# Will this change to a Trainium2 kernel pass its check?

The kernel runs 3 model parts in a row (falcon3, mt5d, qwen306) on the 8 cores of one Trainium2 chip. It is written with Tile and Bass and kept as a source tree under src/, which a build step joins into one file. The check builds it, runs it in the instruction-level simulator with the race detector on, and compares the outputs with a reference. The source before the change passes.

## The change

~~~diff
--- a/src/common/stream.py
+++ b/src/common/stream.py
@@ -14,6 +14,10 @@
         return mark
     def hold(self, *marks):
         self.line.wait(*marks)
+    def hold_for(self, *tensors):
+        sp = self.line.eng
+        sp.keepalive_nop([sp.lower_ap(t[:]) for t in tensors])
+        self.k.section.uses(*tensors)
 class Batch:
     def __init__(self, k, name):
         self.k, self.count, self.tensors = k, Counter(k, name), {}
--- a/src/falcon3/load.py
+++ b/src/falcon3/load.py
@@ -28,9 +28,10 @@
 def wo(k):
     for h in range(2):
         paired(k, k.f.wo, "falcon3_w_o", 4 * h, 4 * h + 4)
-def gate_up(k, group):
+def gate_up(k, group, which="gate up"):
     p = k.f
-    p.ffn_in[group] = [paired(k, w, name, 2 * group, 2 * group + 2) for w, name in ((p.gate, "falcon3_w_gate"), (p.up, "falcon3_w_up"))]
+    for n in which.split():
+        p.ffn_in.setdefault(group, []).append(paired(k, getattr(p, n), "falcon3_w_" + n, 2 * group, 2 * group + 2))
 def down(k):
     src = k.ins["falcon3_w_down"].rearrange("(k p) n -> p k n", p=128)
     k.f.down_in = [k.w.load(k.f.down, k.f.down[:, j, :], src[:, j, :]) for j in range(8)]
--- a/src/mt5d/memory.py
+++ b/src/mt5d/memory.py
@@ -12,7 +12,7 @@
     k.section.uses(p.mem, p.memT, c.ident, k.bank[6], k.bank[7])
 def project(k, free):
     p = k.m
-    k.P.wait(*free)
+    k.P.wait(*free, *p.memT_in)
     b = k.bank[6]
     for m in range(3):
         for j in range(6):
--- a/src/mt5d/qkv.py
+++ b/src/mt5d/qkv.py
@@ -29,7 +29,7 @@
     p = k.m
     k.x.gather(p.k_all[:], p.k[:].rearrange("p i n -> p (i n)"), "R p f -> S p R f")
     for u in range(2):
-        k.x.gather(p.v_all[u][:], p.v[12 * u:12 * u + 12, :], "R p f -> S (R p) f")
+        k.x.gather(p.v_all[u][:], p.v[12 * u:12 * u + 12, :], "R p f -> S (R p) f", block=u == 1)
 def query(k, w, h, bank):
     p = k.m
     k.P.wait(h)
--- a/src/schedule.py
+++ b/src/schedule.py
@@ -10,6 +10,7 @@
 def tables(k, name):
     k.act.preload_act_table_set(name)
 def falcon3(k):
+    p = k.f
     with Section(k):
         tables(k, LN_EXP)
         k.rank = k.pe.partition_id()
@@ -22,6 +23,7 @@
         load.qkv(k)
         load.wo(k)
         load.gate_up(k, 0)
+        load.gate_up(k, 1, "gate")
         front.run(k)
         k.c.make_rest(k)
         attention.start(k)
@@ -32,68 +34,66 @@
     with Section(k):
         attention.second(k)
     attention.send(k, 1)
-    for t in range(2):
-        with Section(k):
-            wo.run(k, t)
-        wo.send(k, t)
+    with Section(k):
+        wo.run(k, 0)
+        k.w.hold_for(p.mix_all[1])
+        load.gate_up(k, 1, "up")
+    wo.send(k, 0)
+    with Section(k):
+        wo.run(k, 1)
+    wo.send(k, 1)
     with Section(k):
         wo.squares(k)
         wo.residual(k)
+        k.w.hold_for(p.x1_all[1])
+        load.gate_up(k, 2)
     wo.send_squares(k)
     wo.send_residual(k)
     with Section(k):
+        tables(k, SILU)
         ffn.start(k)
-        tables(k, SILU)
-        k.w.hold(k.f.started)
-        for group in (1, 2, 3):
-            load.gate_up(k, group)
+        load.gate_up(k, 3)
         load.down(k)
         m_load.first(k)
-        m_load.second(k)
         ffn.finish(k)
         down.first(k)
         down.product(k, (4, 5))
-        k.w.hold(k.f.ffn_done)
+        k.w.hold(p.ffn_done)
+        m_load.memory(k)
+        m_load.second(k)
         m_load.third(k)
-        m_load.memory(k)
     down.send(k, 0, 6)
 def mt5d(k):
     p = k.m
     with Section(k):
         tables(k, LN_EXP)
-        q_load.keys(k)
-        down.product(k, range(6, 11))
-        memory.turn(k)
+        down.product(k, range(6, 13))
         qkv.begin(k, reduce.add_up(k, 0, 6, 4, k.V))
         qkv.mask(k)
-        down.product(k, (11, 12))
+        down.product(k, (13,))
         h = p.norm.end(k.bank[5], p.h[:])
+        down.product(k, (14, 15))
+        free = qkv.keys_values(k, h)
         k.section.uses(p.h)
-        free = qkv.keys_values(k, h)
     qkv.send(k)
     with Section(k):
         qkv.query(k, p.wq, h, 4)
-        down.product(k, (13, 14, 15))
-    down.send(k, 6, 16, block=True)
-    with Section(k):
+        memory.turn(k)
         memory.project(k, free)
-        q_load.values(k)
-        q_load.front(k)
+        k.w.hold_for(p.v_all[1])
+        q_load.keys(k)
     memory.send(k)
-    memory.tail(k)
-    with Section(k):
-        b = reduce.add_up(k, 6, 16, 4, k.A)
-        reduce.rows(k, (0, 1), (b,))
-    reduce.send(k)
-    reduce.store(k)
+    down.send(k, 6, 16)
     with Section(k):
         m_attention.run(k)
         out.add_to_x(k, p.wo, 7)
         p.norm.begin(p.x[:], "mt5d_g_c", p.x_in)
         h = p.norm.end(k.bank[0], p.h[:])
         qkv.query(k, p.wcq, h, 1)
-        q_load.rest(k)
+    memory.tail(k)
     with Section(k):
+        q_load.front(k)
+        q_load.values(k)
         cross.run(k)
         out.add_to_x(k, p.wco, 1)
         p.norm.begin(p.x[:], "mt5d_g_m", p.x_in)
@@ -102,10 +102,15 @@
     k.x.gather(p.h_all[:], p.hn[:].rearrange("p i n -> p (i n)"), "R p f -> S p R f")
     with Section(k):
         tables(k, GELU)
-        k.turner.run(k, 8, (4, 5, 6, 7))
+        k.w.hold_for(p.h_all)
+        q_load.rest(k)
+        b = reduce.add_up(k, 6, 16, 4, k.A)
+        reduce.rows(k, (0, 1), (b,))
+        k.turner.run(k, 8, (5, 6, 7))
     with Section(k):
         m_ffn.run(k)
     m_ffn.send(k)
+    reduce.send(k)
 def qwen306(k):
     p = k.q
     with Section(k):
@@ -123,10 +128,10 @@
         q_attention.mixed(k, done)
         q_ffn.parts(k, p.wo, p.mix, 2, 2, p.part[0], p.mix_in)
     q_ffn.send(k, p.sum1, p.part[0])
+    reduce.store(k)
     with Section(k):
         m_reduce.run(k, (3, 4))
     m_reduce.send(k)
-    m_reduce.store(k)
     with Section(k):
         p.x_in = q_ffn.total(k, p.sum1, 5, p.x)
         p.norm.begin(p.x[:], "qwen306_g_m", p.x_in)
@@ -139,6 +144,7 @@
     with Section(k):
         y2 = q_ffn.total(k, p.sum2, 3, p.y2T)
         q_ffn.rows(k, y2, (5, 6))
+    m_reduce.store(k)
     q_ffn.store(k)
 def run(tc, ins, outs):
     k = Kernel(tc, ins, outs)
~~~

## Review

The diff reorders loads, sends and sections in src/schedule.py and adds hold_for. In what order does the unchanged schedule issue sections, sends and loads?

~~~text
$ cat -n src/schedule.py | sed -n '1,80p'
1	from src.common.consts import Consts
2	from src.common.exchange import Exchange
3	from src.common.kernel import Kernel
4	from src.common.lines import Section
5	from src.common.norms import Columns
6	from src.falcon3 import attention, down, ffn, front, load, plan, reduce, wo
7	from src.mt5d import attention as m_attention, cross, ffn as m_ffn, load as m_load, memory, out, plan as m_plan, qkv, reduce as m_reduce
8	from src.qwen306 import attention as q_attention, cache, ffn as q_ffn, load as q_load, plan as q_plan, qkv as q_qkv
9	LN_EXP, SILU, GELU = "natural_log_exp_and_others", "silu_and_others", "gelu_apprx_tanh_and_others"
10	def tables(k, name):
11	    k.act.preload_act_table_set(name)
12	def falcon3(k):
13	    with Section(k):
14	        tables(k, LN_EXP)
15	        k.rank = k.pe.partition_id()
16	        load.x(k)
17	        load.gain(k)
18	        k.c.make(k)
19	        load.turn_rows(k)
20	        k.c.load(k)
21	        k.c.load_core(k)
22	        load.qkv(k)
23	        load.wo(k)
24	        load.gate_up(k, 0)
25	        front.run(k)
26	        k.c.make_rest(k)
27	        attention.start(k)
28	        front.own_x(k)
29	        attention.first(k)
30	        k.section.uses(*k.c.all)
31	    attention.send(k, 0)
32	    with Section(k):
33	        attention.second(k)
34	    attention.send(k, 1)
35	    for t in range(2):
36	        with Section(k):
37	            wo.run(k, t)
38	        wo.send(k, t)
39	    with Section(k):
40	        wo.squares(k)
41	        wo.residual(k)
42	    wo.send_squares(k)
43	    wo.send_residual(k)
44	    with Section(k):
45	        ffn.start(k)
46	        tables(k, SILU)
47	        k.w.hold(k.f.started)
48	        for group in (1, 2, 3):
49	            load.gate_up(k, group)
50	        load.down(k)
51	        m_load.first(k)
52	        m_load.second(k)
53	        ffn.finish(k)
54	        down.first(k)
55	        down.product(k, (4, 5))
56	        k.w.hold(k.f.ffn_done)
57	        m_load.third(k)
58	        m_load.memory(k)
59	    down.send(k, 0, 6)
60	def mt5d(k):
61	    p = k.m
62	    with Section(k):
63	        tables(k, LN_EXP)
64	        q_load.keys(k)
65	        down.product(k, range(6, 11))
66	        memory.turn(k)
67	        qkv.begin(k, reduce.add_up(k, 0, 6, 4, k.V))
68	        qkv.mask(k)
69	        down.product(k, (11, 12))
70	        h = p.norm.end(k.bank[5], p.h[:])
71	        k.section.uses(p.h)
72	        free = qkv.keys_values(k, h)
73	    qkv.send(k)
74	    with Section(k):
75	        qkv.query(k, p.wq, h, 4)
76	        down.product(k, (13, 14, 15))
77	    down.send(k, 6, 16, block=True)
78	    with Section(k):
79	        memory.project(k, free)
80	        q_load.values(k)
~~~

Lines 1 to 80 showed the old order: memory.turn stood in the first mt5d section at line 66. How does src/common/lines.py order sections, waits and increments?

~~~text
$ cat -n src/common/lines.py | sed -n '1,42p'
1	class Counter:
2	    def __init__(self, k, name):
3	        self.sem, self.n, self.base = k.tc.alloc_semaphore(name), 0, 0
4	        k.counters.append(self)
5	    def up(self, ins, by=1):
6	        ins.then_inc(self.sem, by)
7	        self.n += by
8	        return self, self.n
9	class Line(Counter):
10	    def __init__(self, k, eng, name):
11	        super().__init__(k, name)
12	        self.eng, self.seen = eng, {}
13	    def wait(self, *marks):
14	        for m in marks:
15	            if m is None:
16	                continue
17	            who, n = m
18	            if n > who.base and n > self.seen.get(who, 0):
19	                self.eng.wait_ge(who.sem, n - who.base)
20	                self.seen[who] = n
21	class Section:
22	    def __init__(self, k):
23	        self.k, self.done, self.rest = k, {}, {}
24	    def __enter__(self):
25	        for c in self.k.counters:
26	            c.base = c.n
27	        self.body = self.k.tc.tile_critical(done=self.done)
28	        self.body.__enter__()
29	        self.k.section = self
30	        return self
31	    def finish(self, mark, *tensors):
32	        who, n = mark
33	        self.done.setdefault((who.sem, n - who.base), []).extend(t[:] for t in tensors)
34	    def uses(self, *tensors):
35	        self.rest.update({id(t): t for t in tensors})
36	    def __exit__(self, *exc):
37	        if exc[0] is None:
38	            for c in self.k.counters:
39	                if c.n > c.base:
40	                    self.finish((c, c.n), *(self.rest.values() if isinstance(c, Line) else ()))
41	        self.k.section = None
42	        return self.body.__exit__(*exc)
~~~

Line 2 of src/schedule.py imports Exchange. How does src/common/exchange.py gather, and what does block do there?

~~~text
$ cat -n src/common/exchange.py | sed -n '1,15p'
1	class Exchange:
2	    def __init__(self, k, sems, shared):
3	        self.block = k.tc.collective(replica_groups=[list(range(8))], sems=sems, shared_outs=shared)
4	        self.cc = self.block.__enter__()
5	        self.free = list(self.cc.sems)
6	    def send(self, dst, src, block, **pattern):
7	        sem = self.free.pop(0)
8	        inc = self.cc.remote_dma_broadcast_einops(dst, src, remote_sem=sem, **pattern)
9	        self.cc.wait_inc(sem, inc, acquire=[dst], block_collective=block)
10	    def gather(self, dst, src, pattern, block=False):
11	        self.send(dst, src, block, repeat=pattern)
12	    def scatter(self, dst, src, pattern, block=False):
13	        self.send(dst, src, block, rearrange=pattern)
14	    def close(self):
15	        self.block.__exit__(None, None, None)
~~~

Line 6 of src/schedule.py imports the falcon3 plan. At which offsets does src/falcon3/plan.py place its tensors?

~~~text
$ cat -n src/falcon3/plan.py | sed -n '1,50p'
1	from src.common.arena import BF16, F32
2	from src.common.stages import F_ATT, F_DOWN, F_DOWN2, F_FFN, F_FFN2, F_FRONT, F_WO, F_WO2, M_QKV, M_SELF
3	EARLY = (F_FRONT, F_FRONT)
4	class Plan:
5	    def __init__(self, a):
6	        self.ffn_in = {}
7	        A = a.region("A")
8	        self.x_rows = A.take("f_x_rows", [128, 2, 2048], BF16, EARLY)
9	        self.xT = A.take("f_xT", [128, 16, 256], BF16, EARLY)
10	        self.wq, self.wk, self.wv = (A.take(f"f_w{n}", [128, 16, 256], BF16, EARLY) for n in "qkv")
11	        self.wo = A.take("f_wo", [128, 16, 256], BF16, (F_FRONT, F_WO2))
12	        self.gate, self.up = (a.region(f"B{i}").take(f"f_{n}", [128, 16, 1024], BF16, (F_FRONT, F_FFN)) for i, n in enumerate(("gate", "up")))
13	        self.down = a.region("C").take("f_down", [128, 8, 2048], BF16, (F_FRONT, M_QKV))
14	        E = a.region("E")
15	        self.mix_all = [E.take(f"f_mix_all{t}", [128, 8, 256], BF16, (F_ATT, F_WO2)) for t in range(2)]
16	        self.x1_all = [E.take(f"f_x1_all{t}", [128, 8, 256], BF16, (F_WO, F_FFN2)) for t in range(2)]
17	        self.x1_own = E.take("f_x1_own", [128, 8, 64], BF16, (F_WO2, M_SELF))
18	        self.ssq_all = E.take("f_ssq_all", [8, 256], F32, (F_WO, F_FFN))
19	        self.part_in = a.region("E", 0).take("f_part_in", [128, 8, 512], BF16, (F_DOWN, M_SELF))
20	        self.part = a.region("E", 8).take("f_part", [128, 8, 512], BF16, (F_DOWN, M_QKV))
21	        self.junk = a.region("E", 8).take("f_junk", [128, 2048], BF16, EARLY)
22	        S = a.region("S", 0, 8)
23	        self.q, self.k, self.v = (S.take(f"f_{n}", [128, 2, 256], BF16, (F_FRONT, F_ATT)) for n in "qkv")
24	        self.mix = [S.take(f"f_mix{t}", [128, 256], BF16, (F_ATT, F_WO2)) for t in range(2)]
25	        self.x_ownT = S.take("f_x_ownT", [128, 2, 256], BF16, (F_FRONT, F_WO2))
26	        self.rbc = S.take("f_rbc", [128, 256], F32, (F_FRONT, F_FFN2))
27	        self.small = S.take("f_small", [128, 16], F32, (F_FRONT, F_FFN))
28	        F = a.region("S", 8, 9)
29	        self.t1, self.t2 = (F.take(f"f_t{i}", [128, 2, 256], F32, EARLY) for i in (1, 2))
30	        self.cos, self.sin = (F.take(f"f_{n}", [128, 256], F32, EARLY) for n in ("cos", "sin"))
31	        self.cos_rows, self.sin_rows = (F.take(f"f_{n}_rows", [128, 2, 128], BF16, EARLY) for n in ("cos", "sin"))
32	        self.diag = F.take("f_diag", [128, 2, 128], F32, EARLY)
33	        self.gain, self.gain_raw = F.take("f_gain", [128, 16], F32, EARLY), F.take("f_gain_raw", [128, 16], BF16, EARLY)
34	        W = a.region("S", 8, 8)
35	        self.x1f = [W.take(f"f_x1f{t}", [128, 2, 128], F32, (F_WO, F_FFN)) for t in range(2)]
36	        self.x1g = [W.take(f"f_x1g{t}", [128, 256], BF16, (F_WO, F_FFN)) for t in range(2)]
37	        self.sq = [W.take(f"f_sq{t}", [128, 256], BF16, (F_WO, F_WO2)) for t in range(2)]
38	        self.x1b = W.take("f_x1b", [128, 8, 64], BF16, (F_WO, F_FFN))
39	        self.ssq = W.take("f_ssq", [1, 256], F32, (F_WO, F_FFN))
40	        self.diag2 = W.take("f_diag2", [128, 2, 128], F32, (F_WO, F_FFN))
41	        T = a.region("S", 17, 4)
42	        self.s = [T.take(f"f_s{t}", [128, 256], F32, (F_ATT, F_ATT)) for t in range(2)]
43	        self.p = [T.take(f"f_p{t}", [128, 256], BF16, (F_ATT, F_ATT)) for t in range(2)]
44	        self.pT = [T.take(f"f_pT{t}", [128, 2, 128], BF16, (F_ATT, F_ATT)) for t in range(2)]
45	        self.hid = a.region("S", 0).take("f_hid", [128, 8, 256], BF16, (F_FFN, M_QKV))
46	        self.act = [a.region("S", 4 + 3 * t).take(f"f_act{t}", [128, 256], F32, (F_FFN, F_FFN2)) for t in range(2)]
47	        self.glu = [a.region("S", 16 + 2 * t).take(f"f_glu{t}", [128, 2, 256], F32, (F_FFN, F_FFN2)) for t in range(2)]
48	        Y = a.region("S", 8, 5)
49	        self.y0T = Y.take("f_y0T", [128, 16, 32], BF16, (F_DOWN, M_SELF))
50	        self.y0r = Y.take("f_y0r", [32, 2048], BF16, (F_DOWN, M_SELF))
~~~

Line 7 of src/schedule.py imports the mt5d plan. At which offsets does src/mt5d/plan.py place its tensors?

~~~text
$ cat -n src/mt5d/plan.py | sed -n '1,58p'
1	from src.common.arena import BF16, F32
2	from src.common.stages import F_DOWN2, F_FFN, F_FFN2, F_FRONT, M_CO, M_CROSS, M_FFN, M_MID, M_OUT, M_QKV, M_SELF, Q_ATT, Q_QKV
3	class Plan:
4	    def __init__(self, a):
5	        D = a.region("D")
6	        self.mem = D.take("m_mem", [128, 2, 768], BF16, (F_FRONT, F_DOWN2))
7	        self.memT = D.take("m_memT", [128, 6, 160], BF16, (F_FRONT, M_QKV))
8	        self.wck = D.take("m_wck", [128, 6, 384], BF16, (F_FRONT, M_QKV))
9	        self.wcv = D.take("m_wcv", [128, 6, 384], BF16, (F_FRONT, M_QKV))
10	        D = a.region("D")
11	        self.ck = D.take("m_ck", [128, 3, 160], BF16, (M_QKV, M_SELF))
12	        self.cv = D.take("m_cv", [128, 384], BF16, (M_QKV, M_SELF))
13	        self.cv2 = D.take("m_cv2", [32, 384], BF16, (M_QKV, M_SELF))
14	        C = a.region("C")
15	        self.ck_all = C.take("m_ck_all", [128, 8, 480], BF16, (M_SELF, M_CROSS))
16	        self.cv_all = C.take("m_cv_all", [128, 8, 384], BF16, (M_SELF, M_CROSS))
17	        self.cv_tail = C.take("m_cv_tail", [128, 768], BF16, (M_SELF, M_CROSS))
18	        A = a.region("A")
19	        for n, last in (("wq", M_QKV), ("wk", M_QKV), ("wv", M_QKV), ("wo", M_MID), ("wcq", M_MID)):
20	            setattr(self, n, A.take("m_" + n, [128, 6, 768], BF16, (F_FFN, last)))
21	        B = a.region("B0")
22	        self.wco = B.take("m_wco", [128, 6, 768], BF16, (F_FFN2, M_CO))
23	        self.gate = B.take("m_gate", [128, 6, 256], BF16, (F_FFN2, M_FFN))
24	        self.up = B.take("m_up", [128, 6, 256], BF16, (F_FFN2, M_FFN))
25	        self.down = B.take("m_down", [128, 2, 768], BF16, (F_FFN2, M_FFN))
26	        self.k_all = B.take("m_k_all", [128, 8, 144], BF16, (M_QKV, M_SELF))
27	        self.v_all = [B.take(f"m_v_all{u}", [96, 768], BF16, (M_QKV, M_SELF)) for u in range(2)]
28	        self.h_all = B.take("m_h_all", [128, 8, 144], BF16, (M_CO, M_FFN))
29	        self.part_in = B.take("m_part_in", [128, 8, 144], BF16, (M_FFN, Q_ATT))
30	        self.next_in = B.take("m_next_in", [128, 8, 96], BF16, (M_FFN, Q_QKV))
31	        S = a.region("S", 4, 4)
32	        live = (F_DOWN2, Q_ATT)
33	        self.x = S.take("m_x", [128, 6, 32], F32, live)
34	        self.h = S.take("m_h", [128, 6, 32], BF16, live)
35	        self.hg = S.take("m_hg", [128, 6, 32], F32, live)
36	        self.sq = S.take("m_sq", [128, 6, 32], BF16, live)
37	        self.r = S.take("m_r", [128, 32], F32, live)
38	        self.q = S.take("m_q", [128, 6, 32], BF16, live)
39	        self.mix = S.take("m_mix", [128, 6, 32], BF16, live)
40	        self.mask = S.take("m_mask", [128, 192], F32, live)
41	        self.small = S.take("m_small", [128, 16], F32, live)
42	        S = a.region("S", 13, 8)
43	        self.k = S.take("m_k", [128, 6, 24], BF16, (M_QKV, M_SELF))
44	        self.v = S.take("m_v", [32, 768], BF16, (M_QKV, M_SELF))
45	        self.s = [S.take(f"m_s{i}", [128, 192], F32, (M_SELF, M_SELF)) for i in range(3)]
46	        self.p = [S.take(f"m_p{i}", [128, 192], BF16, (M_SELF, M_SELF)) for i in range(3)]
47	        self.pT = [S.take(f"m_pT{i}", [96, 2, 128], BF16, (M_SELF, M_SELF)) for i in range(3)]
48	        S = a.region("S", 13, 8)
49	        self.cp = [S.take(f"m_cp{i}", [128, 640], BF16, (M_CROSS, M_CROSS)) for i in range(3)]
50	        self.cpT = [S.take(f"m_cpT{i}", [128, 5, 128], BF16, (M_CROSS, M_CROSS)) for i in range(3)]
51	        E = a.region("E", 8, 8)
52	        self.hn = E.take("m_hn", [128, 6, 24], BF16, (M_CO, M_FFN))
53	        self.hid = E.take("m_hid", [128, 2, 192], BF16, (M_FFN, M_FFN))
54	        self.g = [E.take(f"m_g{i}", [128, 192], F32, (M_FFN, M_FFN)) for i in range(2)]
55	        self.part = E.take("m_part", [128, 8, 6, 24], BF16, (M_FFN, Q_ATT))
56	        self.next = E.take("m_next", [128, 6, 16], BF16, (M_FFN, Q_ATT))
57	        self.y1T = E.take("m_y1T", [128, 6, 24], BF16, (M_OUT, Q_ATT))
58	        self.y1r = E.take("m_y1r", [24, 768], BF16, (M_OUT, Q_ATT))
~~~

One hazard is f.down against m.ck_all; open in-section hazards are memory.turn with project, and SILU ahead of ffn.start. What do memory.turn, project, send and tail use?

~~~text
$ cat -n src/mt5d/memory.py | sed -n '1,46p'
1	from src.common.arena import BF16
2	from src.common.tokens import pairs
3	def turn(k):
4	    p, c = k.m, k.c
5	    p.memT_in = []
6	    for t, n, bank, line, copy in ((0, 128, 7, k.V, k.dve.tensor_copy), (1, 32, 6, k.A, k.act.copy)):
7	        b = k.bank[bank].bitcast(BF16)
8	        for j in range(6):
9	            full = k.pe.transpose(b[:, n * j:n * j + n], p.mem[0:n, t, pairs(j)], c.ident[0:n, 0:n])
10	        line.wait(k.P.up(full))
11	        p.memT_in.append(line.up(copy(p.memT[:, :, 128 * t:128 * t + n], b[:, 0:6 * n].rearrange("p (j n) -> p j n", j=6))))
12	    k.section.uses(p.mem, p.memT, c.ident, k.bank[6], k.bank[7])
13	def project(k, free):
14	    p = k.m
15	    k.P.wait(*free)
16	    b = k.bank[6]
17	    for m in range(3):
18	        for j in range(6):
19	            mm = k.pe.matmul(b[:, 160 * m:160 * m + 160], p.wck[:, j, 128 * m:128 * m + 128], p.memT[:, j, :],
20	                             start=m == 0 and j == 0, stop=j == 5, skip_group_check=True)
21	    k.V.wait(k.P.up(mm))
22	    done = [k.V.up(k.dve.tensor_copy(p.ck[:], b[:, 0:480].rearrange("p (m n) -> p m n", m=3)))]
23	    for t, n, dst, bank in ((0, 128, p.cv, 7), (1, 32, p.cv2, 5)):
24	        b = k.bank[bank]
25	        for j in range(6):
26	            mm = k.pe.matmul(b[0:n, 0:384], p.memT[:, j, 128 * t:128 * t + n], p.wcv[:, j, :], start=j == 0, stop=j == 5)
27	        k.A.wait(k.P.up(mm))
28	        done.append(k.A.up(k.act.copy(dst[:], b[0:n, 0:384])))
29	    k.section.uses(p.wck, p.wcv, p.memT, p.ck, p.cv, p.cv2, k.bank[5], k.bank[6], k.bank[7])
30	    return done
31	def send(k):
32	    p = k.m
33	    k.x.gather(p.ck_all[:], p.ck[:].rearrange("p m n -> p (m n)"), "R p f -> S p R f")
34	    k.x.gather(p.cv_all[:], p.cv[:], "R p f -> S p R f")
35	    k.x.gather(k.tail_all[:, :], p.cv2[:], "R p f -> S (R p) f")
36	def tail(k):
37	    p = k.m
38	    k.sp.dma_start(out=p.cv_tail[:].rearrange("p (a f) -> p a f", a=2), in_=k.tail_all[:, :].rearrange("(a p) f -> p a f", a=2))
39	def keys(k, h, lo, hi):
40	    m, i = h // 2, h % 2
41	    a, j = m // 3, m % 3
42	    return k.m.ck_all[64 * i:64 * i + 64, 4 * a:4 * a + 4, 160 * j + lo:160 * j + hi]
43	def values(k, h, tile):
44	    if tile == 4:
45	        return k.m.cv_tail[:, 64 * h:64 * h + 64]
46	    return k.m.cv_all[:, 4 * (h // 6) + tile, 64 * (h % 6):64 * (h % 6) + 64]
~~~

Which banks and marks do down.first, product and send use in src/falcon3/down.py, whose products the change regroups?

~~~text
$ cat -n src/falcon3/down.py | sed -n '1,33p'
1	from src.common.tokens import pairs
2	def move(k, i, b, full):
3	    p = k.f
4	    line, copy = (k.V, k.dve.tensor_copy) if i % 2 else (k.A, k.act.copy)
5	    line.wait(full)
6	    for at, n in ((0, 24), (24, 8)):
7	        src = b[:, 8 * at:8 * at + 8 * n].rearrange("p (s n) -> p s n", s=8)
8	        last = copy(p.part[:, :, 32 * i + at:32 * i + at + n], src)
9	    p.bank_free[i % 4] = line.up(last)
10	def matmul(k, i, j):
11	    p = k.f
12	    k.P.wait(p.hid_in[j], p.down_in[j])
13	    return k.pe.matmul(k.bank[i % 4][:, 0:256], p.down[:, j, pairs(i)], p.hid[:, j, :], start=j == 0, stop=j == 7)
14	def first(k):
15	    p = k.f
16	    k.P.wait(*(p.bank_free[i] for i in range(4)))
17	    for j in range(8):
18	        for i in range(4):
19	            mm = matmul(k, i, j)
20	            if j == 7:
21	                move(k, i, k.bank[i], k.P.up(mm))
22	    k.section.uses(p.down, p.part)
23	def product(k, tiles):
24	    p = k.f
25	    for i in tiles:
26	        k.P.wait(p.bank_free[i % 4])
27	        for j in range(8):
28	            mm = matmul(k, i, j)
29	        move(k, i, k.bank[i % 4], k.P.up(mm))
30	    k.section.uses(p.down, p.hid, p.part, *(k.bank[i % 4] for i in tiles))
31	def send(k, lo, hi, block=False):
32	    p = k.f
33	    k.x.scatter(p.part_in[:, :, 32 * lo:32 * hi], p.part[:, :, 32 * lo:32 * hi], "R p S f -> S p R f", block)
~~~

The diff puts tables(k, SILU) ahead of ffn.start and drops the hold on started. What does ffn.start compute, and which functions does it call?

~~~text
$ cat -n src/falcon3/ffn.py | sed -n '1,61p'
1	from src.common import norms
2	from src.common.kernel import ACT, ALU
3	from src.falcon3.config import DIM
4	def factors(k):
5	    p, rows = k.f, []
6	    b = k.bank[7]
7	    for t in range(2):
8	        mm = k.pe.matmul(b[:, 256 + t:257 + t], p.ssq_all[:, 128 * t:128 * t + 128], k.c.ones_f[0:8, 0:1], start=True, stop=True)
9	    ready = norms.rsqrt(k, p.small[:, 12:14], b[:, 256:258], DIM, k.P.up(mm))
10	    for t in range(2):
11	        k.P.wait(*rows)
12	        rows.append(norms.across(k, p.rbc[:, 128 * t:128 * t + 128], p.small[:, 12 + t:13 + t], p.diag2, b, t, ready))
13	    return rows
14	def gate_up(k, m, t, group):
15	    p = k.f
16	    for i, w in enumerate((p.gate, p.up)):
17	        out = k.bank[m][:, 256 * i + 128 * t:256 * i + 128 * t + 128]
18	        for j in range(4 * group, 4 * group + 4):
19	            mm = k.pe.matmul(out, w[:, j, 128 * m:128 * m + 128], p.x1_all[t][:, j // 2, 128 * (j % 2):128 * (j % 2) + 128],
20	                             start=i == 0 and j == 0 and t == 0, stop=j == 15, skip_group_check=True)
21	    return mm
22	def unit(k, m, full):
23	    p = k.f
24	    g, act = p.glu[m % 2], p.act[m % 2]
25	    last = p.hid_in[m - 2] if m >= 2 else None
26	    k.V.wait(full, *p.rows, last)
27	    scaled = k.V.up(k.dve.tensor_tensor(g[:], k.bank[m][:].rearrange("p (i n) -> p i n", i=2),
28	                                        p.rbc[:].unsqueeze(1).to_broadcast([128, 2, 256]), ALU.mult))
29	    k.A.wait(scaled, last)
30	    p.bank_free[m] = scaled
31	    return k.A.up(k.act.activation(act[:], g[:, 0, :], ACT.Silu))
32	def close(k, m, act_in):
33	    p = k.f
34	    k.V.wait(act_in)
35	    return k.V.up(k.dve.tensor_tensor(p.hid[:, m, :], p.act[m % 2][:], p.glu[m % 2][:, 1, :], ALU.mult))
36	def start(k):
37	    p = k.f
38	    p.hid_in, p.bank_free, p.rows = [], {}, []
39	    for t in range(2):
40	        for m in range(7):
41	            mm = gate_up(k, m, t, 0)
42	            if t == 1 and m == 0:
43	                p.started = k.P.up(mm)
44	    p.rows = factors(k)
45	    k.P.wait(*p.rows)
46	    for t in range(2):
47	        gate_up(k, 7, t, 0)
48	def finish(k):
49	    p, acts = k.f, []
50	    for group in (1, 2, 3):
51	        k.P.wait(*p.ffn_in[group])
52	        for m in range(8):
53	            gate_up(k, m, 0, group)
54	            mm = gate_up(k, m, 1, group)
55	            if group == 3:
56	                acts.append(unit(k, m, k.P.up(mm)))
57	                if m:
58	                    p.hid_in.append(close(k, m - 1, acts[m - 1]))
59	    p.ffn_done = (k.P, k.P.n)
60	    p.hid_in.append(close(k, 7, acts[7]))
61	    k.section.uses(p.gate, p.up, *p.x1_all, p.ssq_all, p.small, p.rbc, p.diag2, *p.glu, *p.act, p.hid, *k.bank, k.c.ones_f, k.c.ident_f, k.c.eps)
~~~

The diff moves down.product around qkv.mask, norm.end and keys_values and sets block for the second v_all gather. Which banks and waits does src/mt5d/qkv.py use?

~~~text
$ cat -n src/mt5d/qkv.py | sed -n '1,38p'
1	from src.common.kernel import ALU
2	from src.common.products import columns, plain
3	def begin(k, y0):
4	    p = k.m
5	    src = k.f.y0T[:, 0:6, :]
6	    p.norm.begin(src, "mt5d_g_a", y0)
7	    k.G.wait(y0)
8	    p.x_in = k.G.up(k.pool.tensor_copy(p.x[:], src))
9	    k.section.uses(k.f.y0T, p.x)
10	def mask(k):
11	    c = k.c
12	    k.dve.tensor_scalar(k.m.mask[:], c.key_at[:], c.core[:, 0:1], -1.0e30, ALU.is_gt, ALU.mult)
13	    k.section.uses(k.m.mask, c.key_at, c.core)
14	def keys_values(k, h):
15	    p = k.m
16	    k.P.wait(h)
17	    full = columns(k, k.bank[6], p.wk, p.h, 6, 6, 32, plain)
18	    k.A.wait(full)
19	    free = [k.A.up(k.act.copy(p.k[:], k.bank[6][:, 0:192].rearrange("p (i n) -> p i n", i=6)[:, :, 0:24]))]
20	    for bank, lo, hi, line, copy in ((7, 0, 512, k.V, k.dve.tensor_copy), (5, 512, 768, k.A, k.act.copy)):
21	        b = k.bank[bank]
22	        for j in range(6):
23	            mm = k.pe.matmul(b[0:32, 0:hi - lo], p.h[:, j, :], p.wv[:, j, lo:hi], start=j == 0, stop=j == 5)
24	        line.wait(k.P.up(mm))
25	        free.append(line.up(copy(p.v[:, lo:hi], b[0:32, 0:hi - lo])))
26	    k.section.uses(p.h, p.wk, p.wv, p.k, p.v, k.bank[5], k.bank[6], k.bank[7])
27	    return free
28	def send(k):
29	    p = k.m
30	    k.x.gather(p.k_all[:], p.k[:].rearrange("p i n -> p (i n)"), "R p f -> S p R f")
31	    for u in range(2):
32	        k.x.gather(p.v_all[u][:], p.v[12 * u:12 * u + 12, :], "R p f -> S (R p) f")
33	def query(k, w, h, bank):
34	    p = k.m
35	    k.P.wait(h)
36	    k.A.wait(columns(k, k.bank[bank], w, p.h, 6, 6, 32, plain))
37	    p.q_in = k.A.up(k.act.copy(p.q[:], k.bank[bank][:, 0:192].rearrange("p (i n) -> p i n", i=6)))
38	    k.section.uses(w, p.h, p.q, k.bank[bank])
~~~

In the change, project waits memT_in for banks 6 and 7. Open: line 9 of ffn.py calls norms.rsqrt after SILU is preloaded. Which engine and function do rsqrt and across use?

~~~text
$ cat -n src/common/norms.py | sed -n '1,38p'
1	from src.common.kernel import ACT, ALU
2	def rsqrt(k, out, total, dim, after):
3	    k.A.wait(after)
4	    k.A.wait(k.A.up(k.act.activation(out, total, ACT.Ln, bias=k.c.eps[0:out.shape[0], :], scale=1.0 / dim)))
5	    return k.A.up(k.act.activation(out, out, ACT.Exp, scale=-0.5))
6	def across(k, out, col, diag, bank, t, after):
7	    c = k.c
8	    k.V.wait(after)
9	    d = k.V.up(k.dve.tensor_scalar(diag[:, t, :], c.ident_f[:], col, None, ALU.mult))
10	    k.P.wait(d)
11	    mm = k.P.up(k.pe.matmul(bank[:, 0:128], c.ones_f[:], diag[:, t, :], start=True, stop=True))
12	    k.A.wait(mm)
13	    return k.A.up(k.act.copy(out, bank[:, 0:128]))
14	class Columns:
15	    def __init__(self, k, tiles, tokens, dim, sq, gained, factor):
16	        self.k, self.tiles, self.tokens, self.dim = k, tiles, tokens, dim
17	        self.sq, self.gained, self.factor, self.read = sq, gained, factor, None
18	    def begin(self, x, gain, after):
19	        k = self.k
20	        k.A.wait(after, self.read)
21	        self.squares = k.A.up(k.act.activation(self.sq[:], x, ACT.Square))
22	        k.V.wait(after)
23	        r = self.tiles // 2
24	        wide = k.c.col(gain).unsqueeze(3).to_broadcast([128, r, 2, self.tokens])
25	        split = "p (r m) n -> p r m n"
26	        self.ready = k.V.up(k.dve.tensor_tensor(self.gained[:].rearrange(split, m=2), x.rearrange(split, m=2), wide, ALU.mult))
27	    def end(self, bank, out):
28	        k, n = self.k, self.tokens
29	        k.P.wait(self.squares)
30	        for i in range(self.tiles):
31	            mm = k.pe.matmul(bank[:, 0:n], k.c.ones[:], self.sq[:, i, :], start=i == 0, stop=i == self.tiles - 1)
32	        self.read = k.P.up(mm)
33	        factor = rsqrt(k, self.factor[:], bank[:, 0:n], self.dim, self.read)
34	        m = out.shape[2]
35	        k.V.wait(factor, self.ready)
36	        k.section.uses(self.sq, self.gained, self.factor, bank, k.c.cols, k.c.ones, k.c.eps)
37	        wide = self.factor[:, 0:m].unsqueeze(1).to_broadcast([128, self.tiles, m])
38	        return k.V.up(k.dve.tensor_tensor(out, self.gained[:, :, 0:m], wide, ALU.mult))
~~~

Lines 2 to 5 of norms.py showed rsqrt runs Ln and Exp on k.act, and ffn.start calls factors at line 44, whose line 9 calls it after the moved SILU preload. Does a function outside the preloaded table set load its own table or fail?

~~~text
$ grep -rnE 'preload_act_table_set|InstLoadActFuncSet|insert_act_table|act_table_load' docs
(library or docs, not printed)
~~~

The grep pointed to docs/trainium-docs/engines/03-scalar-engine.md line 162, which warns that an activation whose function the loaded table set lacks raises no fault and writes wrong values; the clause on the compiler was cut off. Does the compiler insert the load for Ln and Exp behind a SILU preload?

~~~text
$ cat -n docs/trainium-docs/engines/03-scalar-engine.md | sed -n '150,176p'
(library or docs, not printed)
~~~

Line 162 of 03-scalar-engine.md said that on the bass_jit/Tile path Bacc's insert_act_table_loads normally puts a load ahead of every activation that needs one, so Ln after SILU likely costs time alone. The lines read close the hazards of memory.turn with project, and of f.down under ck_all. The bodies of mt5d attention, cross and wo stay unread. Does the check pass?

## Verdict

1. The change prefetches falcon3 weights, moves memory.turn, down.product and reduce, and moves the block from down.send to v_all[1].
2. memory.send into ck_all and cv_all, over f.down: the block at down.send(6, 16) guarded it. Now products 14 and 15 precede keys_values in one section; qkv.py 26 lists p.v, so v_all[1] arrives after those peers finish, and the block holds memory.send.
3. memory.turn and project share banks 6 and 7, and ck, cv and cv2 lie on mem (D offset 0): project waits memT_in, and the copies wait for P (memory.py 21 and 27), behind the transposes.
4. No cycle was found.
5. The heaviest risk is Ln and Exp after the SILU preload: line 162 of 03-scalar-engine.md says that on the bass_jit/Tile path the loads are normally inserted, so likely just time.
6. mt5d attention, cross and wo were not read and stay open, weighed low.

Forecast: passes.

## The check

~~~text
tile_stack_falcon3_mt5d_qwen306.py: 40 modules, 1558 lines
Relative error of output 0 in the simulator: 4.502e-03
Relative error of output 1 in the simulator: 7.178e-03
Relative error of output 2 in the simulator: 7.170e-03
1 passed
~~~

## What the pass rests on

The changed kernel passed, with relative errors of 4.502e-03, 7.178e-03 and 7.170e-03. The SILU order did no harm, though the pass shows no reason. memory.turn and project now share one section body, a tile_critical, and Tile adds no waits between the instructions of such a body. Does the wait on memT_in at line 15 of src/mt5d/memory.py carry the safety of memT?

The change puts memory.turn ahead of project in one section body. Line 15 of src/mt5d/memory.py holds k.P until the copies by V and A have written memT and emptied banks 7 and 6. The marks in free belong to an earlier section and are skipped by lines.py 18. Without memT_in, the first matmul of project likely reads columns of memT before their copy, and overwrites bank 6 while the copy by k.act may still read it, so the run should fail in the simulator.

~~~diff
--- a/src/mt5d/memory.py
+++ b/src/mt5d/memory.py
@@ -12,7 +12,7 @@
     k.section.uses(p.mem, p.memT, c.ident, k.bank[6], k.bank[7])
 def project(k, free):
     p = k.m
-    k.P.wait(*free, *p.memT_in)
+    k.P.wait(*free)
     b = k.bank[6]
     for m in range(3):
         for j in range(6):
~~~

The build should pass and the simulated run should fail in project's first matmuls: likely an uninitialized or conflicting read of m_memT, otherwise a RaceCondition between that matmul and a copy on m_memT or bank6.

~~~text
tile_stack_falcon3_mt5d_qwen306.py: 40 modules, 1558 lines
E   concourse.bass_interp.WorkerFailure: Worker process crashed during simulation: 1 (exit code 1), 2 (exit code 1), 6 (exit code 1), 7 (exit code 1), 8 (exit code 1)
E   Worker 1 raised RuntimeError: Attempt to read data for sbuf tensor timed_kernel/m_memT_165 (id: 78) accessed memory that's uninitialized [len(self.mem_ids) = 172]
E   caused by RuntimeError: in instruction I-1820: OpDebugInfo(OpDebugInfoData { op_name: None, tensorizer_id: None, filename: Some("tile_stack_falcon3_mt5d_qwen306.py"), lineno: Some(835), bass_funcname: Some("mt5d_memory__project"), kernel_name: Some("test_tile_stack_falcon3_mt5d_qwen306:timed_kernel"), 
E   (The other workers' errors are in this exception's `raised`, and on stderr.)
1 failed
~~~

## Why

The change puts memory.turn and project into one section body, opened by tile_critical at line 27 of src/common/lines.py; by docs/trainium-docs/programming-models/02-tile.md, Tile puts no waits between the instructions of such a body. In src/mt5d/memory.py, line 11 collects the marks of the V and A copies into memT, and the changed project waits for them on P before its first matmul. With that wait taken out, the run stopped in mt5d_memory__project on an uninitialized read of m_memT; with it, the check passed. The runs do not isolate bank 6, the moved Pool block or the SILU preload. In these runs, project's reads of memT held where turn stood in an earlier section, or shared its section with P waiting on memT_in, and failed where they shared it without that wait.

Read before the verdict: src/schedule.py:1-80, src/common/lines.py:1-42, src/common/exchange.py:1-15, src/falcon3/plan.py:1-50, src/mt5d/plan.py:1-58, src/mt5d/memory.py:1-46, src/falcon3/down.py:1-33, src/falcon3/ffn.py:1-61, src/mt5d/qkv.py:1-38, src/common/norms.py:1-38, docs/trainium-docs/engines/03-scalar-engine.md:150-176.
